# Will this change to a Trainium2 kernel pass its check?

The kernel runs 3 model parts in a row (loftr, wavlm, wan) on the 8 cores of one Trainium2 chip. It is written with Tile and Bass and kept as a source tree under src/, which a build step joins into one file. The check builds it, runs it in the instruction-level simulator with the race detector on, and compares the outputs with a reference. The source before the change passes.

## The change

~~~diff
--- a/src/common/order.py
+++ b/src/common/order.py
@@ -1,7 +1,6 @@
 from src.common.kernel import F32, P
-def stage(k, name):
+def stage(k):
     k.tc.no_sync_barrier()
-    k.stream.at(name)
 def warm(k, n):
     ps = k.spare.tile([P, 512], F32, "warm")
     for _ in range(n):
--- a/src/common/qkv.py
+++ b/src/common/qkv.py
@@ -8,14 +8,16 @@
     _, stationary, kts, t = plain(copy)
     return lambda i, a, n: h[:, a // c : (a + n) // c, i, :], stationary, kts, t
 def feature_tile(k, h, w, col, evacuate):
-    moving, _, kts, t = h
+    (moving, _, kts, t), first = h, None
     for a, n in chunks(t, 512):
         ps = k.banks.tile([P, n], F32, "qk")
         for i in range(kts):
             x = moving(i, a, n)
             out = ps[:] if len(x.shape) == 2 else ps[:].rearrange("p (r c) -> p r c", r=x.shape[1])
-            k.nc.tensor.matmul(out, w[:, i, col : col + P], x, start=i == 0, stop=i == kts - 1)
+            one = k.nc.tensor.matmul(out, w[:, i, col : col + P], x, start=i == 0, stop=i == kts - 1)
+            first = first or one
         evacuate(a, ps)
+    return first
 def values(k, h, w, col, d, bias, out):
     _, stationary, kts, t = h
     wide = d + d // 2
--- a/src/common/stream.py
+++ b/src/common/stream.py
@@ -1,4 +1,5 @@
 from dataclasses import dataclass
+from concourse import mybir
 DEPTH = 5
 @dataclass
 class Load:
@@ -8,16 +9,20 @@
     def __init__(self, k, loads):
         self.k, self.loads, self.count = k, loads, 0
         self.ring = [k.tc.alloc_semaphore(f"stream{i}") for i in range(DEPTH)]
-    def at(self, stage):
+    def at(self, stage, gate=None):
         for load in self.loads:
             if self.k.arena.bufs[load.name].born == stage:
-                self.issue(load)
-    def issue(self, load):
+                self.issue(load, gate)
+                gate = None
+    def issue(self, load, gate=None):
         tile = self.k.tile(load.name)
-        pieces = list(load.pieces(self.k, tile))
-        sem = self.ring[self.count % DEPTH]
+        self.section(load.name, tile, list(load.pieces(self.k, tile)), self.ring[self.count % DEPTH], gate)
         self.count += 1
-        with self.k.tc.tile_critical(name=f"load_{load.name}", done={(sem, 16 * len(pieces)): [tile[:]]}):
+    def section(self, name, tile, pieces, sem, gate=None):
+        with self.k.tc.tile_critical(name=f"load_{name}", done={(sem, 16 * len(pieces)): [tile[:]]}) as section:
+            if gate is not None:
+                info = mybir.DependencyInfo(mybir.DependencyClass.Sync, mybir.DependencyReason.DATA)
+                self.k.tc.add_manual_dep(section, gate.ins.name, info, reason="queue policy")
             for dst, src in pieces:
                 self.k.nc.sync.dma_start(out=dst, in_=src).then_inc(sem, 16)
 
--- a/src/common/tokenmlp.py
+++ b/src/common/tokenmlp.py
@@ -1,15 +1,17 @@
 from src.common.fmnorm import down
 from src.common.kernel import ACT, ALU, F32, P
 def project(k, pairs_of, n_tiles, t, done):
-    per = 512 // t
+    per, first = 512 // t, None
     for a in range(0, n_tiles, per):
         m = min(per, n_tiles - a)
         ps = k.banks.tile([P, m, t], F32, "proj")
         for i in range(m):
             pairs = list(pairs_of(a + i))
             for j, (lhsT, rhs) in enumerate(pairs):
-                k.nc.tensor.matmul(ps[:, i, :], lhsT, rhs, start=j == 0, stop=j == len(pairs) - 1)
+                one = k.nc.tensor.matmul(ps[:, i, :], lhsT, rhs, start=j == 0, stop=j == len(pairs) - 1)
+                first = first or one
         done(a, ps)
+    return first
 def cols(w, kt, n):
     return w[:, kt, n * P : (n + 1) * P]
 def gelu_into(k, pre, hid, bias):
--- a/src/common/vectors.py
+++ b/src/common/vectors.py
@@ -1,30 +1,33 @@
 from src.common.arena import Buf
 from src.common.kernel import BF16, F32, P
-def plan(layer, rows, first, last):
-    return [Buf(f"{layer}_rows", (P, P), BF16, first, first), Buf(f"{layer}_cols", (P, rows), F32, first, last)]
+def plan(layer, rows, first, used, last):
+    return [Buf(f"{layer}_rows", (P, P), BF16, first, used), Buf(f"{layer}_cols", (P, rows), F32, used, last)]
 class Columns:
-    def __init__(self, k, layer, parts, queue="sync"):
-        rows, cols = k.tile(f"{layer}_rows"), k.tile(f"{layer}_cols")
-        k.nc.vector.memset(rows[:], 0.0)
-        top, self.spans, whole_queue = 0, {}, getattr(k.nc, queue)
+    def __init__(self, k, layer, parts):
+        self.k, self.layer, self.spans = k, layer, {}
+        rows, self.cols = k.tile(f"{layer}_rows"), k.tile(f"{layer}_cols")
+        k.nc.gpsimd.memset(rows[:], 0.0)
+        top, loads = 0, []
         for key, pieces in parts:
             end = 0
             for at, n, src in pieces:
                 row, end = top + at // P, max(end, at + n)
                 full = n // P if at % P == 0 else 0
                 if full:
-                    whole_queue.dma_start(out=rows[row : row + full, :], in_=src[0 : full * P].rearrange("(n p) -> n p", p=P))
+                    loads.append((rows[row : row + full, :], src[0 : full * P].rearrange("(n p) -> n p", p=P)))
                 if n % P:
                     tail = src[full * P : n] if full else src
-                    dst = rows[row + full : row + full + 1, at % P : at % P + n % P]
-                    (whole_queue if full else k.nc.sync).dma_start(out=dst, in_=tail.rearrange("(o p) -> o p", o=1))
+                    loads.append((rows[row + full : row + full + 1, at % P : at % P + n % P], tail.rearrange("(o p) -> o p", o=1)))
             self.spans[key] = (top, top + (end + P - 1) // P)
             top = self.spans[key][1]
-        assert top <= cols.shape[1], (layer, top)
-        ps = k.spare.tile([P, P], BF16, f"{layer}_cols")
-        k.nc.tensor.transpose(ps[:, 0:P], rows[:], k.consts.eye)
-        k.nc.vector.tensor_copy(out=cols[:, 0:top], in_=ps[:, 0:top])
-        self.cols = cols
+        self.top = top
+        assert top <= self.cols.shape[1], (layer, top)
+        k.stream.section(f"{layer}_rows", rows, loads, k.tc.alloc_semaphore(f"{layer}_rows"))
+    def turn(self):
+        k, ps = self.k, self.k.spare.tile([P, P], BF16, f"{self.layer}_cols")
+        k.nc.tensor.transpose(ps[:, 0:P], k.tile(f"{self.layer}_rows")[:], k.consts.eye)
+        k.nc.vector.tensor_copy(out=self.cols[:, 0 : self.top], in_=ps[:, 0 : self.top])
+        return self
     def __getitem__(self, key):
         a, b = self.spans[key]
         return self.cols[:, a:b]
--- a/src/loftr/norm.py
+++ b/src/loftr/norm.py
@@ -4,10 +4,9 @@
 from src.common.kernel import ACT, ALU, BF16, P
 from src.common.matmul import transpose
 from src.loftr.config import EPS, HEAD, KT, OWN, T, TAIL, TILES
-def load_own(k):
-    own, x = k.tile("l_own"), k.ins["loftr_x"]
-    k.nc.sync.dma_start(out=own[0:HEAD, :], in_=x[bass.ds(k.pid * HEAD, HEAD), :])
-    k.nc.sync.dma_start(out=own[HEAD:OWN, :], in_=x[bass.ds(k.pid * TAIL + 512, TAIL), :])
+def own_rows(k, tile):
+    x = k.ins["loftr_x"]
+    return [(tile[0:HEAD, :], x[bass.ds(k.pid * HEAD, HEAD), :]), (tile[HEAD:OWN, :], x[bass.ds(k.pid * TAIL + 512, TAIL), :])]
 def residual(k, cols):
     own = k.tile("l_own")
     ps = k.banks.tile([P, KT, OWN], BF16, "own")
--- a/src/loftr/plan.py
+++ b/src/loftr/plan.py
@@ -3,7 +3,8 @@
 from src.common.kernel import BF16, F32, P
 from src.common.stream import Load
 from src.common.vectors import whole
-from src.loftr.config import D, HIDDEN, KT, OWN, T, TILES, WIDE
+from src.loftr.norm import own_rows
+from src.loftr.config import D, HEAD, HIDDEN, KT, OWN, T, TILES, WIDE
 def buffers():
     b = [
         Buf("l_x", (P, TILES, KT * P), BF16, "start", "l.norm"),
@@ -30,16 +31,18 @@
         Buf("l_wdn", (P, HIDDEN // P, KT * P), BF16, "start", "l.mlp"),
         Buf("l_pre", (P, HIDDEN // P, OWN), F32, "l.mlp", "l.mlp"),
         Buf("l_hid", (P, HIDDEN // P, OWN), BF16, "l.mlp", "l.mlp"),
-        Buf("l_y", (P, KT, OWN), BF16, "l.mlp", "w.proj"),
+        Buf("l_y", (P, KT, HEAD), BF16, "l.mlp", "w.proj"),
+        Buf("l_yall", (P, KT, OWN), BF16, "l.mlp", "w.qkv"),
     ]
     b += tokennorm.plan("l_ln", TILES, "l.norm") + attend.plan("l", TILES, D, "l.attn") + fmnorm.plan("l_ln2", KT, OWN, "l.proj")
     b += collect.plan("l", OWN, KT, "l.mlp", "w.proj")
-    return b + vectors.plan("l", 64, "start", "l.mlp")
+    return b + vectors.plan("l", 64, "start", "l.norm", "l.mlp")
 def loads():
     def rows(name):
         return lambda k, t: [(t[:], k.ins[name].rearrange("(kt p) c -> p kt c", p=P))]
     return [
         Load("l_x", lambda k, t: [(t[:, i], k.ins["loftr_x"][i * P : (i + 1) * P, :]) for i in range(TILES)]),
+        Load("l_own", own_rows),
         Load("l_wqkv", lambda k, t: headsplit.weight_pieces(k, t, D, *(k.ins[f"loftr_w_{c}"] for c in "qkv"))),
         Load("l_wo", lambda k, t: headsplit.head_rows(t[0:D], k.ins["loftr_w_o"], D) + headsplit.half_rows(t[D:WIDE], k.ins["loftr_w_o"], D)),
         Load("l_wup", rows("loftr_w_mup")),
@@ -49,5 +52,5 @@
     i = k.ins
     parts = [(c, whole(i[f"loftr_{c}"])) for c in ("g_a", "b_a", "b_o", "g_m", "b_m", "b_mup", "b_mdown")]
     parts += [(c, headsplit.columns(k, i[f"loftr_{c}"], D, "q")) for c in ("b_q", "b_k")]
-    return vectors.Columns(k, "l", parts, "scalar")
+    return vectors.Columns(k, "l", parts)
 
--- a/src/loftr/tail.py
+++ b/src/loftr/tail.py
@@ -10,11 +10,12 @@
     def done(a, ps):
         span = slice(a, a + ps.shape[1])
         k.nc.vector.tensor_tensor(out=x1[:, span, :], in0=ps[:], in1=k.tile("l_res")[:, span, :], op=ALU.add)
-    tokenmlp.project(k, pairs, KT, OWN, done)
+    first = tokenmlp.project(k, pairs, KT, OWN, done)
     fmnorm.layernorm(k, "l_ln2", x1[:], k.tile("l_h2")[:], EPS, cols["g_m"], cols["b_m"])
+    return first
 def mlp(k, cols):
     h, wup, wdn, hid = k.tile("l_h2"), k.tile("l_wup"), k.tile("l_wdn"), k.tile("l_hid")
-    x1, y = k.tile("l_x1"), k.tile("l_y")
+    x1, y, every = k.tile("l_x1"), k.tile("l_y"), k.tile("l_yall")
     k.nc.vector.tensor_tensor(out=x1[:], in0=x1[:], in1=down(cols["b_mdown"], OWN), op=ALU.add)
     tokenmlp.project(
         k,
@@ -23,12 +24,15 @@
     )
     def done(a, ps):
         span = slice(a, a + ps.shape[1])
-        k.nc.vector.tensor_tensor(out=y[:, span, :], in0=ps[:], in1=x1[:, span, :], op=ALU.add)
+        for out, cut in ((y[:, span, :], slice(0, HEAD)), (every[:, span, HEAD:], slice(HEAD, OWN))):
+            k.nc.vector.tensor_tensor(out=out, in0=ps[:, :, cut], in1=x1[:, span, cut], op=ALU.add)
     tokenmlp.project(k, lambda n: ((tokenmlp.cols(wdn, i, n), hid[:, i, :]) for i in range(HIDDEN // P)), KT, OWN, done)
 def hand_over(k):
-    k.exchange.gather(k.tile("w_xT")[:], k.tile("l_y")[:, :, 0:HEAD], "R p k c -> S p R k c")
+    k.exchange.gather(k.tile("w_xT")[:], k.tile("l_y")[:], "R p k c -> S p R k c")
 def output(k):
-    collect(k, "l", k.tile("l_y")[:])
+    every = k.tile("l_yall")
+    k.nc.gpsimd.tensor_copy(out=every[:, :, 0:HEAD], in_=k.tile("l_y")[:])
+    collect(k, "l", every[:])
 def store_output(k):
     store(k, "l", k.outs[0], [(slice(0, 512), slice(0, HEAD)), (slice(512, 640), slice(HEAD, OWN))])
 
--- a/src/schedule.py
+++ b/src/schedule.py
@@ -40,73 +40,73 @@
         wavlm(k)
         wan(k)
 def loftr(k):
+    k.l_cols = cols = l_plan.columns(k)
     k.stream.at("start")
-    l_norm.load_own(k)
-    k.l_cols = cols = l_plan.columns(k)
     value_bias(k, "loftr_b_v", l_plan.D, k.tile("l_bv"))
-    stage(k, "l.norm")
-    l_norm.run(k, cols)
-    stage(k, "l.qkv")
-    k.w_cols = w_plan.columns(k)
+    k.w_cols, k.n_cols = w_plan.columns(k), n_plan.columns(k)
     value_bias(k, "wavlm_b_v", l_plan.D, k.tile("w_bv"))
-    k.n_cols = n_plan.columns(k)
     value_bias(k, "wan_b_v", WAN_D, k.tile("n_bv"))
     k.nc.sync.dma_start(out=k.tile("n_bcv")[:], in_=k.ins["wan_b_cv"].rearrange("(o n) -> o n", o=1))
+    stage(k)
+    l_norm.run(k, cols.turn())
+    stage(k)
     l_attention.project(k, cols)
-    stage(k, "l.attn")
+    stage(k)
     l_attention.run(k)
-    stage(k, "l.proj")
-    l_tail.project(k, cols)
-    stage(k, "l.mlp")
+    stage(k)
+    k.stream.at("l.proj", l_tail.project(k, cols))
+    stage(k)
     l_tail.mlp(k, cols)
     l_tail.hand_over(k)
 def wavlm(k):
-    cols = k.w_cols
-    stage(k, "w.qkv")
+    cols = k.w_cols.turn()
+    k.n_cols.turn()
     l_tail.output(k)
     w_tail.residual(k, cols)
+    n_modulation.silu(k, k.n_cols)
+    stage(k)
+    k.stream.at("w.qkv", w_attention.project(k, cols))
+    stage(k)
+    w_attention.run(k)
+    stage(k)
+    l_tail.store_output(k)
     n_modulation.make(k, k.n_cols)
-    k.tc.no_sync_barrier()
-    w_attention.project(k, cols)
-    stage(k, "w.attn")
-    w_attention.run(k)
-    stage(k, "w.proj")
-    l_tail.store_output(k)
+    stage(k)
+    k.stream.at("w.proj", w_tail.project(k, cols))
+    stage(k)
+    w_tail.mlp(k, cols)
     n_modulation.derive(k, k.n_cols)
-    n_rope.tables(k)
-    k.tc.no_sync_barrier()
-    w_tail.project(k, cols)
-    stage(k, "w.mlp")
-    w_tail.mlp(k, cols)
     n_weights.effective(k)
     n_weights.biases(k, k.n_cols)
     n_tail.first_norm(k)
 def wan(k):
     cols = k.n_cols
-    stage(k, "n.qkv")
+    stage(k)
     w_tail.output(k)
+    stage(k)
+    k.stream.at("n.qkv", n_attention.project(k))
+    n_rope.tables(k)
+    stage(k)
     n_memory.make(k, cols)
-    k.tc.no_sync_barrier()
-    n_attention.project(k)
-    stage(k, "n.rope")
+    stage(k)
+    k.stream.at("n.rope", n_attention.normalize(k))
     n_memory.share(k)
-    n_attention.normalize(k)
-    stage(k, "n.attn")
+    stage(k)
     n_attention.run(k)
-    stage(k, "n.proj")
+    stage(k)
     w_tail.store_output(k)
     n_memory.scale(k)
-    k.tc.no_sync_barrier()
-    n_tail.project(k)
+    stage(k)
+    k.stream.at("n.proj", n_tail.project(k))
     n_tail.queries(k, cols)
-    stage(k, "n.cross")
+    stage(k)
     n_cross.run(k)
-    stage(k, "n.co")
+    stage(k)
     n_tail.output(k, cols)
-    stage(k, "n.up")
+    stage(k)
     n_mlp.up(k, cols)
-    stage(k, "n.down")
+    stage(k)
     n_mlp.down_parts(k)
-    stage(k, "n.out")
+    stage(k)
     n_mlp.finish(k)
 
--- a/src/wan/attention.py
+++ b/src/wan/attention.py
@@ -7,12 +7,13 @@
 def project(k):
     h, w = qkv.gathered(k, k.tile("n_nT"), k.tile("n_nP")), k.tile("n_weff")
     bias, gain, sums = k.tile("n_bias"), k.tile("n_gain"), k.tile("n_sums")
+    firsts = []
     for i in range(4):
         one = slice(i, i + 1)
         def evacuate(a, ps):
             k.nc.scalar.activation(out=k.tile(f"n_sq{i}")[:], in_=ps[:], func=ACT.Square, bias=bias[:, one])
             k.nc.vector.tensor_scalar(out=k.tile(f"n_raw{i}")[:], in0=ps[:], scalar1=bias[:, one], scalar2=gain[:, one], op0=ALU.add, op1=ALU.mult)
-        qkv.feature_tile(k, h, w, i * P, evacuate)
+        firsts.append(qkv.feature_tile(k, h, w, i * P, evacuate))
     for i in (0, 1):
         ps = k.banks.tile([1, T], F32, "sums")
         k.nc.tensor.matmul(ps[:], k.consts.ones[:, 0:1], k.tile(f"n_sq{2 * i}")[:], start=True, stop=False)
@@ -20,13 +21,15 @@
         k.nc.vector.tensor_copy(out=sums[:, i, :], in_=ps[:])
     k.exchange.gather(k.tile("n_sumall")[:], sums[:], "R p i c -> S (R p) i c")
     qkv.values(k, h, w, 4 * D, D, k.tile("n_bveff")[:], k.tile("n_v"))
+    return firsts[0]
 def normalize(k):
-    every, root = k.tile("n_sumall"), k.tile("n_root")
+    every, root, firsts = k.tile("n_sumall"), k.tile("n_root"), []
     for i in (0, 1):
         ps = k.banks.tile([P, T], F32, "root")
-        k.nc.tensor.matmul(ps[:], k.consts.ones8, every[:, i, :], start=True, stop=True)
+        firsts.append(k.nc.tensor.matmul(ps[:], k.consts.ones8, every[:, i, :], start=True, stop=True))
         inv_root(k, root[:, i, :], ps[:], F, EPS)
     rope.turn(k, root)
+    return firsts[0]
 def run(k):
     probs = (k.tile("n_p0"), k.tile("n_p1"))
     for slot in (0, 1):
--- a/src/wan/modulation.py
+++ b/src/wan/modulation.py
@@ -1,8 +1,9 @@
 from src.common.kernel import ACT, ALU, F32, P
 from src.wan.config import GATE1, GATE2, KT, MODS, SCALE1, SCALE2, SHIFT1
+def silu(k, cols):
+    k.nc.scalar.activation(out=k.tile("n_silu")[:], in_=cols["cond"], func=ACT.Silu)
 def make(k, cols):
     w, s, own = k.tile("n_wmod"), k.tile("n_silu"), k.tile("n_modown")
-    k.nc.scalar.activation(out=s[:], in_=cols["cond"], func=ACT.Silu)
     ps = k.spare.tile([P, MODS], F32, "mod")
     for c in range(MODS):
         for i in range(KT):
--- a/src/wan/plan.py
+++ b/src/wan/plan.py
@@ -7,34 +7,34 @@
 QKV = 4 * D + WIDE
 def early():
     return [
-        Buf("n_wmod", (P, KT, MODS * P), BF16, "l.norm", "w.qkv"),
-        Buf("n_silu", (P, KT), BF16, "w.qkv", "w.qkv"),
-        Buf("n_modown", (P, MODS), F32, "w.qkv", "w.qkv"),
-        Buf("n_mod", (P, 8, MODS), F32, "w.qkv", "n.out"),
-        Buf("n_modx", (P, 4, KT), F32, "w.attn", "n.out"),
-        Buf("n_shift", (P, KT), BF16, "w.attn", "w.proj"),
-        Buf("n_mem", (P, KT * P), BF16, "w.qkv", "n.qkv"),
-        Buf("n_memT", (P, KT, P), BF16, "n.qkv", "n.qkv"),
-        Buf("n_wck", (P, KT, GROUP * D), BF16, "w.qkv", "n.qkv"),
-        Buf("n_wcv", (P, KT, GROUP * D), BF16, "w.qkv", "n.qkv"),
-        Buf("n_bcv", (1, GROUP * D), BF16, "start", "n.qkv"),
-        Buf("n_bv", (1, WIDE), BF16, "start", "w.mlp"),
+        Buf("n_wmod", (P, KT, MODS * P), BF16, "l.proj", "w.proj"),
+        Buf("n_silu", (P, KT), BF16, "w.qkv", "w.proj"),
+        Buf("n_modown", (P, MODS), F32, "w.proj", "w.proj"),
+        Buf("n_mod", (P, 8, MODS), F32, "w.proj", "n.out"),
+        Buf("n_modx", (P, 4, KT), F32, "w.proj", "n.out"),
+        Buf("n_shift", (P, KT), BF16, "w.proj", "n.qkv"),
+        Buf("n_mem", (P, KT * P), BF16, "n.qkv", "n.rope"),
+        Buf("n_memT", (P, KT, P), BF16, "n.rope", "n.rope"),
+        Buf("n_wck", (P, KT, GROUP * D), BF16, "n.qkv", "n.rope"),
+        Buf("n_wcv", (P, KT, GROUP * D), BF16, "n.qkv", "n.rope"),
+        Buf("n_bcv", (1, GROUP * D), BF16, "start", "n.rope"),
+        Buf("n_bv", (1, WIDE), BF16, "start", "n.qkv"),
         Buf("n_bveff", (1, WIDE), BF16, "w.mlp", "n.qkv"),
-        Buf("n_ckraw", (P, GROUP, P), F32, "n.qkv", "n.qkv"),
-        Buf("n_cksq", (P, GROUP, P), BF16, "n.qkv", "n.qkv"),
-        Buf("n_ckown", (P, GROUP, P), BF16, "n.qkv", "n.rope"),
-        Buf("n_cvown", (P, GROUP * D), BF16, "n.qkv", "n.rope"),
-        Buf("n_cksum", (1, P), F32, "n.qkv", "n.rope"),
-        Buf("n_ckall", (8, P), F32, "n.qkv", "n.proj"),
+        Buf("n_ckraw", (P, GROUP, P), F32, "n.rope", "n.rope"),
+        Buf("n_cksq", (P, GROUP, P), BF16, "n.rope", "n.rope"),
+        Buf("n_ckown", (P, GROUP, P), BF16, "n.rope", "n.attn"),
+        Buf("n_cvown", (P, GROUP * D), BF16, "n.rope", "n.attn"),
+        Buf("n_cksum", (1, P), F32, "n.rope", "n.attn"),
+        Buf("n_ckall", (8, P), F32, "n.rope", "n.proj"),
         Buf("n_ckr", (P, 2, P), F32, "n.proj", "n.proj"),
-        Buf("n_ck", (P, 8, GROUP, P), BF16, "n.qkv", "n.cross"),
-        Buf("n_cv", (P, 8, GROUP * D), BF16, "n.qkv", "n.cross"),
-        Buf("n_trig", (P, 2, TILES, D // 2), BF16, "w.qkv", "w.proj"),
-        Buf("n_trig2", (P, 2, TILES, D // 2, 2), BF16, "w.proj", "w.proj"),
-        Buf("n_cos", (P, T), BF16, "w.proj", "n.rope"),
-        Buf("n_sin", (P, T), BF16, "w.proj", "n.rope"),
-        Buf("n_wraw", (P, KT, QKV), BF16, "w.attn", "w.mlp"),
-        Buf("n_wtmp", (P, QKV), F32, "w.mlp", "w.mlp"),
+        Buf("n_ck", (P, 8, GROUP, P), BF16, "n.rope", "n.cross"),
+        Buf("n_cv", (P, 8, GROUP * D), BF16, "n.rope", "n.cross"),
+        Buf("n_trig", (P, 2, TILES, D // 2), BF16, "n.qkv", "n.qkv"),
+        Buf("n_trig2", (P, 2, TILES, D // 2, 2), BF16, "n.qkv", "n.qkv"),
+        Buf("n_cos", (P, T), BF16, "n.qkv", "n.rope"),
+        Buf("n_sin", (P, T), BF16, "n.qkv", "n.rope"),
+        Buf("n_wraw", (P, KT, QKV), BF16, "w.proj", "n.qkv"),
+        Buf("n_wtmp", (P, QKV), F32, "w.mlp", "n.qkv"),
         Buf("n_weff", (P, HALF, QKV), BF16, "w.mlp", "n.qkv"),
         Buf("n_bias", (P, 4), F32, "w.mlp", "n.qkv"),
         Buf("n_gain", (P, 4), F32, "w.mlp", "n.qkv"),
@@ -63,10 +63,10 @@
 def tail():
     pairs = HEADS // 2
     return [
-        Buf("n_woA", (D, 8, F), BF16, "w.mlp", "n.proj"),
-        Buf("n_woB", (D // 2, 8, F), BF16, "n.qkv", "n.proj"),
-        Buf("n_wcq", (P, KT, F), BF16, "n.qkv", "n.proj"),
-        Buf("n_wco", (P, KT, F), BF16, "n.rope", "n.co"),
+        Buf("n_woA", (D, 8, F), BF16, "n.rope", "n.proj"),
+        Buf("n_woB", (D // 2, 8, F), BF16, "n.rope", "n.proj"),
+        Buf("n_wcq", (P, KT, F), BF16, "n.rope", "n.proj"),
+        Buf("n_wco", (P, KT, F), BF16, "n.proj", "n.co"),
         Buf("n_res", (P, KT, OWN), F32, "n.qkv", "n.proj"),
         Buf("n_x1", (P, KT, OWN), F32, "n.proj", "n.co"),
         Buf("n_x1b", (P, KT, OWN), BF16, "n.proj", "n.proj"),
@@ -82,8 +82,8 @@
         Buf("n_x2", (P, KT, OWN), F32, "n.co", "n.out"),
         Buf("n_h", (P, KT, OWN), BF16, "n.co", "n.up"),
         Buf("n_hT", (P, SENDS, 8, KT // SENDS, OWN), BF16, "n.co", "n.up"),
-        Buf("n_wup", (P, KT, UP), BF16, "n.cross", "n.up"),
-        Buf("n_wdn", (P, len(UP_TILES), F), BF16, "n.cross", "n.down"),
+        Buf("n_wup", (P, KT, UP), BF16, "n.proj", "n.up"),
+        Buf("n_wdn", (P, len(UP_TILES), F), BF16, "n.proj", "n.down"),
         Buf("n_hid", (P, len(UP_TILES), T), BF16, "n.up", "n.down"),
         Buf("n_part", (P, SENDS, 8, KT // SENDS, OWN), BF16, "n.down", "n.out"),
         Buf("n_parts", (P, SENDS, 8, KT // SENDS, OWN), BF16, "n.down", "n.out"),
@@ -91,7 +91,7 @@
         Buf("n_ysum", (P, KT, OWN), F32, "n.out", "n.out"),
     ] + fmnorm.plan("n_ln1", HALF, OWN, "w.mlp") + fmnorm.plan("n_ln2", KT, OWN, "n.co") + collect.plan("n", OWN, KT, "n.out", "n.out")
 def buffers():
-    return early() + attention() + tail() + vectors.plan("n", 104, "l.qkv", "n.out")
+    return early() + attention() + tail() + vectors.plan("n", 104, "start", "w.qkv", "n.out")
 def loads():
     def rows(name):
         return lambda k, t: [(t[:], k.ins[name].rearrange("(kt p) c -> p kt c", p=P))]
@@ -101,10 +101,10 @@
         return [(t[0:n, i, :], k.ins["wan_w_down"][a : a + n, :]) for i, (a, n) in enumerate(UP_TILES)]
     return [
         Load("n_wmod", rows("wan_w_mod")),
+        Load("n_trig", trig),
         Load("n_mem", lambda k, t: [(t[:], k.ins["wan_mem"][:, :])]),
         Load("n_wck", rows("wan_w_ck")),
         Load("n_wcv", rows("wan_w_cv")),
-        Load("n_trig", trig),
         Load("n_wraw", lambda k, t: headsplit.weight_pieces(k, t, D, *(k.ins[f"wan_w_{c}"] for c in "qkv"))),
         Load("n_woA", lambda k, t: headsplit.head_rows(t[:], k.ins["wan_w_o"], D)),
         Load("n_woB", lambda k, t: headsplit.half_rows(t[:], k.ins["wan_w_o"], D)),
--- a/src/wan/tail.py
+++ b/src/wan/tail.py
@@ -22,7 +22,7 @@
         k.nc.vector.tensor_tensor(out=x1[:, span, :], in0=ps[:], in1=down(gate[:, span], OWN), op=ALU.mult)
         k.nc.vector.tensor_tensor(out=x1[:, span, :], in0=x1[:, span, :], in1=res[:, span, :], op=ALU.add)
         k.nc.scalar.copy(out=k.tile("n_x1b")[:, span, :], in_=x1[:, span, :])
-    tokenmlp.project(k, pairs, KT, OWN, done)
+    return tokenmlp.project(k, pairs, KT, OWN, done)
 def queries(k, cols):
     x, w, raw, sq, r, q = (k.tile(n) for n in ("n_x1b", "n_wcq", "n_cqraw", "n_cqsq", "n_cqr", "n_cq"))
     def done(a, ps):
--- a/src/wavlm/attention.py
+++ b/src/wavlm/attention.py
@@ -7,9 +7,10 @@
         k.nc.vector.tensor_scalar(out=k.tile("w_q")[:], in0=ps[:], scalar1=cols["b_q"], scalar2=SCALE, op0=ALU.add, op1=ALU.mult)
     def k_out(a, ps):
         k.nc.vector.tensor_scalar(out=k.tile("w_k")[:], in0=ps[:], scalar1=cols["b_k"], scalar2=None, op0=ALU.add)
-    qkv.feature_tile(k, h, w, 0, q_out)
+    first = qkv.feature_tile(k, h, w, 0, q_out)
     qkv.feature_tile(k, h, w, 2 * D, k_out)
     qkv.values(k, h, w, 4 * D, D, k.tile("w_bv")[:], k.tile("w_v"))
+    return first
 def run(k):
     q, kk, bias = k.tile("w_q"), k.tile("w_k"), k.tile("w_hankel")
     flip, probs = k.consts.flip, (k.tile("w_p0"), k.tile("w_p1"))
--- a/src/wavlm/plan.py
+++ b/src/wavlm/plan.py
@@ -10,9 +10,9 @@
     b = [
         Buf("w_xT", (P, 8, KT, OWN), BF16, "l.mlp", "w.qkv"),
         Buf("w_xP", (P, KT, T), BF16, "w.qkv", "w.qkv"),
-        Buf("w_wqkv", (P, KT, 4 * D + WIDE), BF16, "l.norm", "w.qkv"),
+        Buf("w_wqkv", (P, KT, 4 * D + WIDE), BF16, "l.proj", "w.qkv"),
         Buf("w_bv", (1, WIDE), BF16, "start", "w.qkv"),
-        Buf("w_hankel", (P, 2, 3 * P), BF16, "l.norm", "w.attn"),
+        Buf("w_hankel", (P, 2, 3 * P), BF16, "l.proj", "w.attn"),
         Buf("w_q", (P, T), BF16, "w.qkv", "w.attn"),
         Buf("w_k", (P, T), BF16, "w.qkv", "w.attn"),
         Buf("w_v", (P, TILES, WIDE + 2), BF16, "w.qkv", "w.attn"),
@@ -20,7 +20,7 @@
         Buf("w_p1", (P, TILES, BLOCK), BF16, "w.attn", "w.attn"),
         Buf("w_send", (WIDE, T), BF16, "w.attn", "w.attn"),
         Buf("w_got", (WIDE, 8, OWN), BF16, "w.attn", "w.proj"),
-        Buf("w_wo", (WIDE, 8, KT * P), BF16, "l.norm", "w.proj"),
+        Buf("w_wo", (WIDE, 8, KT * P), BF16, "l.proj", "w.proj"),
         Buf("w_res", (P, KT, OWN), F32, "w.qkv", "w.proj"),
         Buf("w_x1", (P, KT, OWN), F32, "w.proj", "w.proj"),
         Buf("w_x2", (P, KT, OWN), F32, "w.proj", "w.mlp"),
@@ -31,12 +31,12 @@
         Buf("w_y", (P, KT, OWN), BF16, "w.mlp", "n.proj"),
     ]
     for i in range(UP_PARTS):
-        b.append(Buf(f"w_wup{i}", (P, KT, HIDDEN // UP_PARTS), BF16, "l.norm", "w.mlp"))
+        b.append(Buf(f"w_wup{i}", (P, KT, HIDDEN // UP_PARTS), BF16, "w.qkv", "w.mlp"))
     for i in range(DOWN_PARTS):
-        b.append(Buf(f"w_wdn{i}", (P, HIDDEN // P, KT * P // DOWN_PARTS), BF16, "l.attn", "w.mlp"))
+        b.append(Buf(f"w_wdn{i}", (P, HIDDEN // P, KT * P // DOWN_PARTS), BF16, "w.proj", "w.mlp"))
     b += attend.plan("w", TILES, D, "w.attn") + softmax.plan("w", TILES, "w.attn") + fmnorm.plan("w_ln1", KT, OWN, "w.proj")
     b += fmnorm.plan("w_ln2", KT, OWN, "w.mlp") + collect.plan("w", OWN, KT, "n.qkv", "n.proj")
-    return b + vectors.plan("w", 72, "l.qkv", "w.mlp")
+    return b + vectors.plan("w", 72, "start", "w.qkv", "w.mlp")
 def hankel(k, tile):
     src = k.ins["wavlm_pos_bias"]
     first = BIAS_MID - (2 * P - 1)
--- a/src/wavlm/tail.py
+++ b/src/wavlm/tail.py
@@ -10,12 +10,13 @@
         k.nc.vector.tensor_tensor(out=out[:, span, :], in0=ps[:], in1=res[:, span, :], op=ALU.add)
     return done
 def residual(k, cols):
-    k.nc.vector.tensor_tensor(out=k.tile("w_res")[:], in0=k.tile("l_y")[:, :, 0:OWN], in1=down(cols["b_o"], OWN), op=ALU.add)
+    k.nc.vector.tensor_tensor(out=k.tile("w_res")[:], in0=k.tile("l_y")[:], in1=down(cols["b_o"], OWN), op=ALU.add)
 def project(k, cols):
     got, wo, x1 = k.tile("w_got"), k.tile("w_wo"), k.tile("w_x1")
     pairs = lambda n: ((wo[:, r, n * P : (n + 1) * P], got[:, r, :]) for r in range(8))
-    tokenmlp.project(k, pairs, KT, OWN, added(k, x1, k.tile("w_res")))
+    first = tokenmlp.project(k, pairs, KT, OWN, added(k, x1, k.tile("w_res")))
     fmnorm.layernorm(k, "w_ln1", x1[:], k.tile("w_h")[:], EPS, cols["g_a"], cols["b_a"], wide=k.tile("w_x2")[:])
+    return first
 def mlp(k, cols):
     h, hid, x2, x3 = k.tile("w_h"), k.tile("w_hid"), k.tile("w_x2"), k.tile("w_x3")
     k.nc.vector.tensor_tensor(out=x2[:], in0=x2[:], in1=down(cols["b_down"], OWN), op=ALU.add)
~~~

## Review

The diff issues the loads through explicit stream.at calls and drops the name from stage. How are the kernel, the arena and the streams set up in src/schedule.py?

~~~text
$ cat -n src/schedule.py | sed -n '1,75p'
1	from contextlib import ExitStack
2	from src.common import consts, headsplit
3	from src.common.arena import Arena, Banks
4	from src.common.exchange import Exchange
5	from src.common.kernel import Kernel
6	from src.common.order import stage
7	from src.common.stream import Stream
8	from src.loftr import attention as l_attention
9	from src.loftr import norm as l_norm
10	from src.loftr import plan as l_plan
11	from src.loftr import tail as l_tail
12	from src.wan import attention as n_attention
13	from src.wan import cross as n_cross
14	from src.wan import memory as n_memory
15	from src.wan import mlp as n_mlp
16	from src.wan import modulation as n_modulation
17	from src.wan import plan as n_plan
18	from src.wan import rope as n_rope
19	from src.wan import tail as n_tail
20	from src.wan import weights as n_weights
21	from src.wan.config import D as WAN_D
22	from src.wavlm import attention as w_attention
23	from src.wavlm import plan as w_plan
24	from src.wavlm import tail as w_tail
25	STAGES = ["start", "l.norm", "l.qkv", "l.attn", "l.proj", "l.mlp", "w.qkv", "w.attn", "w.proj", "w.mlp"]
26	STAGES += ["n.qkv", "n.rope", "n.attn", "n.proj", "n.cross", "n.co", "n.up", "n.down", "n.out"]
27	def value_bias(k, name, d, tile):
28	    for at, n, src in headsplit.columns(k, k.ins[name], d, "v"):
29	        k.nc.sync.dma_start(out=tile[0:1, at : at + n], in_=src.rearrange("(o n) -> o n", o=1))
30	def run(tc, ins, outs):
31	    with ExitStack() as stack:
32	        k = Kernel(tc, ins, outs)
33	        bufs = consts.plan("start", "n.out") + l_plan.buffers() + w_plan.buffers() + n_plan.buffers()
34	        k.arena = Arena(k, bufs, STAGES, stack)
35	        k.banks, k.spare = Banks(k.arena, range(0, 6), "m"), Banks(k.arena, (6, 7), "s")
36	        k.stream, k.exchange = Stream(k, l_plan.loads() + w_plan.loads() + n_plan.loads()), Exchange(k)
37	        k.nc.scalar.preload_act_table_set("natural_log_exp_and_others")
38	        k.consts = consts.Consts(k)
39	        loftr(k)
40	        wavlm(k)
41	        wan(k)
42	def loftr(k):
43	    k.stream.at("start")
44	    l_norm.load_own(k)
45	    k.l_cols = cols = l_plan.columns(k)
46	    value_bias(k, "loftr_b_v", l_plan.D, k.tile("l_bv"))
47	    stage(k, "l.norm")
48	    l_norm.run(k, cols)
49	    stage(k, "l.qkv")
50	    k.w_cols = w_plan.columns(k)
51	    value_bias(k, "wavlm_b_v", l_plan.D, k.tile("w_bv"))
52	    k.n_cols = n_plan.columns(k)
53	    value_bias(k, "wan_b_v", WAN_D, k.tile("n_bv"))
54	    k.nc.sync.dma_start(out=k.tile("n_bcv")[:], in_=k.ins["wan_b_cv"].rearrange("(o n) -> o n", o=1))
55	    l_attention.project(k, cols)
56	    stage(k, "l.attn")
57	    l_attention.run(k)
58	    stage(k, "l.proj")
59	    l_tail.project(k, cols)
60	    stage(k, "l.mlp")
61	    l_tail.mlp(k, cols)
62	    l_tail.hand_over(k)
63	def wavlm(k):
64	    cols = k.w_cols
65	    stage(k, "w.qkv")
66	    l_tail.output(k)
67	    w_tail.residual(k, cols)
68	    n_modulation.make(k, k.n_cols)
69	    k.tc.no_sync_barrier()
70	    w_attention.project(k, cols)
71	    stage(k, "w.attn")
72	    w_attention.run(k)
73	    stage(k, "w.proj")
74	    l_tail.store_output(k)
75	    n_modulation.derive(k, k.n_cols)
~~~

Lines 25-38 show one STAGES list, an Arena built over all Buf entries, banks 0-5 and 6-7, and Stream built from every plan's loads. The name born in the diff's stream.at belongs to arena.bufs. How does src/common/arena.py place two buffers, and what orders a later tenant after an earlier one?

~~~text
$ cat -n src/common/arena.py | sed -n '1,75p'
1	from dataclasses import dataclass
2	from concourse import bass, mybir
3	from src.common.kernel import BF16, F32
4	BANKS, BANK_BYTES = 8, 2048
5	SBUF_BYTES = 204 * 1024
6	SIZES = {F32: 4, BF16: 2, mybir.dt.int32: 4}
7	@dataclass
8	class Buf:
9	    name: str
10	    shape: tuple
11	    dtype: object
12	    born: str
13	    dies: str
14	    offset: int = -1
15	    @property
16	    def bytes(self):
17	        n = SIZES[self.dtype]
18	        for d in self.shape[1:]:
19	            n *= d
20	        return (n + 31) // 32 * 32
21	def first_fit(bufs, at):
22	    done = []
23	    for b in bufs:
24	        rivals = [d for d in done if at[d.born] <= at[b.dies] and at[b.born] <= at[d.dies]]
25	        spots = [0] + sorted(d.offset + d.bytes for d in rivals)
26	        b.offset = next(s for s in spots if all(s + b.bytes <= d.offset or d.offset + d.bytes <= s for d in rivals))
27	        done.append(b)
28	    return max(b.offset + b.bytes for b in done)
29	def place(bufs, stages):
30	    at = {s: i for i, s in enumerate(stages)}
31	    assert all(at[b.born] <= at[b.dies] for b in bufs), [b for b in bufs if at[b.born] > at[b.dies]]
32	    area = lambda b: b.bytes * (at[b.dies] - at[b.born] + 1)
33	    keys = [lambda b: -b.bytes, lambda b: -area(b), lambda b: (-(b.bytes // 8192), at[b.born]), lambda b: (-(b.bytes // 8192), -at[b.dies])]
34	    orders = [sorted(bufs, key=key) for key in keys]
35	    best = min(range(len(orders)), key=lambda i: first_fit(orders[i], at))
36	    peak = first_fit(orders[best], at)
37	    assert peak <= SBUF_BYTES, f"the plan needs {peak} bytes"
38	    return peak
39	class Arena:
40	    def __init__(self, k, bufs, stages, stack):
41	        names = [b.name for b in bufs]
42	        assert len(set(names)) == len(names), [n for n in names if names.count(n) > 1]
43	        self.peak = place(bufs, stages)
44	        self.bufs, self.tiles = {b.name: b for b in bufs}, {}
45	        self.pool = stack.enter_context(k.tc.tile_pool(name="arena", bufs=1))
46	        self.psum = stack.enter_context(k.tc.tile_pool(name="banks", bufs=1, space=bass.MemoryType.PSUM))
47	    def tile(self, name):
48	        if name not in self.tiles:
49	            b = self.bufs[name]
50	            self.tiles[name] = self.pool.tile(list(b.shape), b.dtype, name=name, tag=name, offset=b.offset)
51	        return self.tiles[name]
52	class Banks:
53	    def __init__(self, arena, banks, label):
54	        self.arena, self.banks, self.label, self.n = arena, list(banks), label, 0
55	    def tile(self, shape, dtype=F32, what="ps"):
56	        bank = self.banks[self.n % len(self.banks)]
57	        self.n += 1
58	        name = f"{self.label}_{what}_{self.n}"
59	        return self.arena.psum.tile(list(shape), dtype, name=name, tag=name, offset=bank * BANK_BYTES)
~~~

Lines 21-30 give two buffers the same offset only if their stage intervals are disjoint; line 50 passes the offset to pool.tile, and these lines do not show what orders the tenants. The diff puts a gate on the section in src/common/stream.py. How does this file rotate semaphores and counts?

~~~text
$ cat -n src/common/stream.py | sed -n '1,24p'
1	from dataclasses import dataclass
2	DEPTH = 5
3	@dataclass
4	class Load:
5	    name: str
6	    pieces: object
7	class Stream:
8	    def __init__(self, k, loads):
9	        self.k, self.loads, self.count = k, loads, 0
10	        self.ring = [k.tc.alloc_semaphore(f"stream{i}") for i in range(DEPTH)]
11	    def at(self, stage):
12	        for load in self.loads:
13	            if self.k.arena.bufs[load.name].born == stage:
14	                self.issue(load)
15	    def issue(self, load):
16	        tile = self.k.tile(load.name)
17	        pieces = list(load.pieces(self.k, tile))
18	        sem = self.ring[self.count % DEPTH]
19	        self.count += 1
20	        with self.k.tc.tile_critical(name=f"load_{load.name}", done={(sem, 16 * len(pieces)): [tile[:]]}):
21	            for dst, src in pieces:
22	                self.k.nc.sync.dma_start(out=dst, in_=src).then_inc(sem, 16)
~~~

The same hunk of the diff passes done= with a semaphore and a count to tile_critical and reuses each of five ring semaphores. Where does the library define tile_critical, done handling, add_manual_dep and no_sync_barrier?

~~~text
$ grep -rnE 'def tile_critical|done_sem|def add_manual_dep|def no_sync_barrier|done:|done\b.*sem|\bdone=|def alloc_semaphore' lib/concourse
(library or docs, not printed)
~~~

The stream uses five ring semaphores and gives each load a threshold of 16 per piece, at lines 18-22, with no clear there. The grep pointed to tile_critical at lib/concourse/tile_rust.pyi line 849 and no_sync_barrier at line 824. What do they state about waiting, counting, clearing and engine order?

~~~text
$ cat -n lib/concourse/tile_rust.pyi | sed -n '815,894p'
(library or docs, not printed)
~~~

The stub does not state what done= does with counts. The diff moves the call of n_modulation.make and the birth of n_mod to w.proj, and hand_over now sends the whole of l_y. How does Exchange, built at schedule.py line 36, ensure that the destination bytes on another core are free?

~~~text
$ cat -n src/common/exchange.py | sed -n '1,60p'
1	from contextlib import contextmanager
2	from src.common.kernel import EVERY
3	def gathering(dst, src, pattern):
4	    return dst, src, {"repeat": pattern}
5	def scattering(dst, src, pattern):
6	    return dst, src, {"rearrange": pattern}
7	class Round:
8	    def __init__(self, cc):
9	        self.cc, self.n = cc, 0
10	    def send(self, transfer):
11	        dst, src, pattern = transfer
12	        sem = self.cc.sems[self.n]
13	        self.n += 1
14	        inc = self.cc.remote_dma_broadcast_einops(dst, src, remote_sem=sem, **pattern)
15	        self.cc.wait_inc(sem, inc, acquire=[dst])
16	class Exchange:
17	    def __init__(self, k):
18	        self.k = k
19	    @contextmanager
20	    def round(self, dsts):
21	        with self.k.tc.collective(replica_groups=EVERY, shared_outs=list(dsts), sems=len(dsts)) as cc:
22	            yield Round(cc)
23	    def together(self, *transfers):
24	        with self.round([t[0] for t in transfers]) as r:
25	            for t in transfers:
26	                r.send(t)
27	    def gather(self, dst, src, pattern):
28	        self.together(gathering(dst, src, pattern))
29	    def scatter(self, dst, src, pattern):
30	        self.together(scattering(dst, src, pattern))
~~~

Lines 21-22 wrap each exchange in tc.collective with shared_outs; those lines alone do not show how the destination is held back. The diff makes new tile_critical sections with done= for the rows tiles and gives some load sections a gate. What do the pages in docs/ state about done= counts, reuse of a semaphore, shared_outs and bytes at a fixed offset?

~~~text
$ grep -rnE 'done=|shared_outs|offset=|add_manual_dep|no_sync_barrier' docs
(library or docs, not printed)
~~~

The grep pointed to docs/trainium-docs/programming-models/02-tile.md: lines 48 and 87 cover waits at shared offsets and other cores' writes, line 147 says that done= counts from a section's entry, and the text from line 149 on lists the orders that Tile adds and those that the kernel has to give. Which duty, above all for two sections in flight on one ring semaphore or for memset before a section, decides this change?

~~~text
$ cat -n docs/trainium-docs/programming-models/02-tile.md | sed -n '136,182p'
(library or docs, not printed)
~~~

Lines 147-157 of 02-tile.md show that section counts are relative to entry and that a core's own increment of a listed semaphore waits for the count of the section before, so ring reuse stays ordered. In the diff Columns.__init__ takes the cols tile at start although its Buf is born at its used stage. Do the offset rules count such a tile from its allocation or from its first write?

~~~text
$ cat -n docs/trainium-docs/programming-models/02-tile.md | sed -n '46,96p'
(library or docs, not printed)
~~~

Lines 48-58 of 02-tile.md answer that waits follow the first write, so taking a handle early is harmless. The stream.at calls after the change name start, l.proj, w.qkv, w.proj, n.qkv, n.rope and n.proj, and Columns loses its queue argument. Is each weight buffer of the plans born at one of these stages, and who calls Columns or load_own?

~~~text
$ grep -rnE 'Buf\(f?"[lwn]_(w[a-z]|own|x"|xT|hankel|mem"|trig"|y)|Columns\(|load_own|^(D|KT|T|F|OWN|HEAD|TAIL|HIDDEN|WIDE|UP|TILES|GROUP|MODS|HALF|[A-Z_]+, ?[A-Z_, ]*) = ' src
src/wan/config.py:2:T, MEM, D, F, HIDDEN, HEADS = 512, 256, 128, 1536, 4480, 12
src/wan/config.py:3:KT, HALF, TILES, WIDE = F // P, F // P // 2, T // P, D + D // 2
src/wan/config.py:4:EPS, SCALE = 1e-6, 0.088388348
src/wan/config.py:5:OWN = T // CORES
src/wan/config.py:6:MODS = 6 * KT // CORES
src/wan/config.py:7:UP = HIDDEN // CORES
src/wan/config.py:9:GROUP = 3
src/wan/plan.py:10:        Buf("n_wmod", (P, KT, MODS * P), BF16, "l.norm", "w.qkv"),
src/wan/plan.py:16:        Buf("n_mem", (P, KT * P), BF16, "w.qkv", "n.qkv"),
src/wan/plan.py:18:        Buf("n_wck", (P, KT, GROUP * D), BF16, "w.qkv", "n.qkv"),
src/wan/plan.py:19:        Buf("n_wcv", (P, KT, GROUP * D), BF16, "w.qkv", "n.qkv"),
src/wan/plan.py:32:        Buf("n_trig", (P, 2, TILES, D // 2), BF16, "w.qkv", "w.proj"),
src/wan/plan.py:36:        Buf("n_wraw", (P, KT, QKV), BF16, "w.attn", "w.mlp"),
src/wan/plan.py:37:        Buf("n_wtmp", (P, QKV), F32, "w.mlp", "w.mlp"),
src/wan/plan.py:38:        Buf("n_weff", (P, HALF, QKV), BF16, "w.mlp", "n.qkv"),
src/wan/plan.py:66:        Buf("n_woA", (D, 8, F), BF16, "w.mlp", "n.proj"),
src/wan/plan.py:67:        Buf("n_woB", (D // 2, 8, F), BF16, "n.qkv", "n.proj"),
src/wan/plan.py:68:        Buf("n_wcq", (P, KT, F), BF16, "n.qkv", "n.proj"),
src/wan/plan.py:69:        Buf("n_wco", (P, KT, F), BF16, "n.rope", "n.co"),
src/wan/plan.py:85:        Buf("n_wup", (P, KT, UP), BF16, "n.cross", "n.up"),
src/wan/plan.py:86:        Buf("n_wdn", (P, len(UP_TILES), F), BF16, "n.cross", "n.down"),
src/wan/plan.py:90:        Buf("n_y", (P, KT, OWN), BF16, "n.out", "n.out"),
src/wan/plan.py:91:        Buf("n_ysum", (P, KT, OWN), F32, "n.out", "n.out"),
src/wan/plan.py:121:    return vectors.Columns(k, "n", parts)
src/wavlm/config.py:2:T, D, F, HIDDEN, BLOCK = 512, 64, 768, 3072, 256
src/wavlm/config.py:3:KT, TILES, WIDE = F // P, T // P, D + D // 2
src/wavlm/config.py:4:EPS, SCALE = 1e-5, 0.125
src/wavlm/config.py:5:OWN = T // CORES
src/wavlm/plan.py:8:UP_PARTS, DOWN_PARTS = 3, 3
src/wavlm/plan.py:11:        Buf("w_xT", (P, 8, KT, OWN), BF16, "l.mlp", "w.qkv"),
src/wavlm/plan.py:13:        Buf("w_wqkv", (P, KT, 4 * D + WIDE), BF16, "l.norm", "w.qkv"),
src/wavlm/plan.py:15:        Buf("w_hankel", (P, 2, 3 * P), BF16, "l.norm", "w.attn"),
src/wavlm/plan.py:23:        Buf("w_wo", (WIDE, 8, KT * P), BF16, "l.norm", "w.proj"),
src/wavlm/plan.py:31:        Buf("w_y", (P, KT, OWN), BF16, "w.mlp", "n.proj"),
src/wavlm/plan.py:34:        b.append(Buf(f"w_wup{i}", (P, KT, HIDDEN // UP_PARTS), BF16, "l.norm", "w.mlp"))
src/wavlm/plan.py:36:        b.append(Buf(f"w_wdn{i}", (P, HIDDEN // P, KT * P // DOWN_PARTS), BF16, "l.attn", "w.mlp"))
src/wavlm/plan.py:66:    return vectors.Columns(k, "w", parts)
src/schedule.py:44:    l_norm.load_own(k)
src/common/arena.py:4:BANKS, BANK_BYTES = 8, 2048
src/common/headsplit.py:3:GROUP = 3
(54 lines in all)
~~~

The 40 lines shown of 54 cut off the loftr plan, so its births and other load_own callers stay partly open; the births that the diff gives the loaded w_ and n_ weights all meet stream.at names. With n_wup and n_wdn added at n.proj, how many bytes live there?

~~~text
$ cat -n src/wan/plan.py | sed -n '36,97p'
36	        Buf("n_wraw", (P, KT, QKV), BF16, "w.attn", "w.mlp"),
37	        Buf("n_wtmp", (P, QKV), F32, "w.mlp", "w.mlp"),
38	        Buf("n_weff", (P, HALF, QKV), BF16, "w.mlp", "n.qkv"),
39	        Buf("n_bias", (P, 4), F32, "w.mlp", "n.qkv"),
40	        Buf("n_gain", (P, 4), F32, "w.mlp", "n.qkv"),
41	    ]
42	def attention():
43	    b = [
44	        Buf("n_n", (P, HALF, OWN), BF16, "w.mlp", "n.qkv"),
45	        Buf("n_nT", (P, 8, HALF, OWN), BF16, "w.mlp", "n.qkv"),
46	        Buf("n_nP", (P, HALF, T), BF16, "n.qkv", "n.qkv"),
47	        Buf("n_v", (P, TILES, WIDE + 2), BF16, "n.qkv", "n.attn"),
48	        Buf("n_sums", (1, 2, T), F32, "n.qkv", "n.rope"),
49	        Buf("n_sumall", (8, 2, T), F32, "n.qkv", "n.rope"),
50	        Buf("n_root", (P, 2, T), F32, "n.rope", "n.rope"),
51	        Buf("n_sendA", (D, T), BF16, "n.attn", "n.proj"),
52	        Buf("n_sendB", (D // 2, T), BF16, "n.attn", "n.proj"),
53	        Buf("n_gotA", (D, 8, OWN), BF16, "n.attn", "n.proj"),
54	        Buf("n_gotB", (D // 2, 8, OWN), BF16, "n.attn", "n.proj"),
55	        Buf("n_p0", (P, TILES, T), BF16, "n.attn", "n.attn"),
56	        Buf("n_p1", (P, TILES, T), BF16, "n.attn", "n.attn"),
57	    ]
58	    for i in range(4):
59	        b += [Buf(f"n_sq{i}", (P, T), BF16, "n.qkv", "n.qkv"), Buf(f"n_raw{i}", (P, T), BF16, "n.qkv", "n.rope")]
60	        b += [Buf(f"n_c{i}", (P, T), BF16, "n.rope", "n.rope"), Buf(f"n_s{i}", (P, T), BF16, "n.rope", "n.rope")]
61	        b += [Buf(f"n_qk{i}", (P, T), BF16, "n.rope", "n.attn")]
62	    return b + attend.plan("n", TILES, D, "n.attn") + softmax.plan("n", TILES, "n.attn")
63	def tail():
64	    pairs = HEADS // 2
65	    return [
66	        Buf("n_woA", (D, 8, F), BF16, "w.mlp", "n.proj"),
67	        Buf("n_woB", (D // 2, 8, F), BF16, "n.qkv", "n.proj"),
68	        Buf("n_wcq", (P, KT, F), BF16, "n.qkv", "n.proj"),
69	        Buf("n_wco", (P, KT, F), BF16, "n.rope", "n.co"),
70	        Buf("n_res", (P, KT, OWN), F32, "n.qkv", "n.proj"),
71	        Buf("n_x1", (P, KT, OWN), F32, "n.proj", "n.co"),
72	        Buf("n_x1b", (P, KT, OWN), BF16, "n.proj", "n.proj"),
73	        Buf("n_cqraw", (P, KT, OWN), F32, "n.proj", "n.cross"),
74	        Buf("n_cqsq", (P, KT, OWN), BF16, "n.proj", "n.cross"),
75	        Buf("n_cqr", (P, OWN), F32, "n.proj", "n.cross"),
76	        Buf("n_cq", (P, KT, OWN), BF16, "n.proj", "n.cross"),
77	        Buf("n_cmax", (P, pairs), F32, "n.cross", "n.cross"),
78	        Buf("n_csum", (P, pairs), F32, "n.cross", "n.cross"),
79	        Buf("n_cp", (P, pairs, MEM), BF16, "n.cross", "n.cross"),
80	        Buf("n_cpT", (P, pairs, 2, P), BF16, "n.cross", "n.cross"),
81	        Buf("n_cmix", (P, KT, OWN), BF16, "n.cross", "n.co"),
82	        Buf("n_x2", (P, KT, OWN), F32, "n.co", "n.out"),
83	        Buf("n_h", (P, KT, OWN), BF16, "n.co", "n.up"),
84	        Buf("n_hT", (P, SENDS, 8, KT // SENDS, OWN), BF16, "n.co", "n.up"),
85	        Buf("n_wup", (P, KT, UP), BF16, "n.cross", "n.up"),
86	        Buf("n_wdn", (P, len(UP_TILES), F), BF16, "n.cross", "n.down"),
87	        Buf("n_hid", (P, len(UP_TILES), T), BF16, "n.up", "n.down"),
88	        Buf("n_part", (P, SENDS, 8, KT // SENDS, OWN), BF16, "n.down", "n.out"),
89	        Buf("n_parts", (P, SENDS, 8, KT // SENDS, OWN), BF16, "n.down", "n.out"),
90	        Buf("n_y", (P, KT, OWN), BF16, "n.out", "n.out"),
91	        Buf("n_ysum", (P, KT, OWN), F32, "n.out", "n.out"),
92	    ] + fmnorm.plan("n_ln1", HALF, OWN, "w.mlp") + fmnorm.plan("n_ln2", KT, OWN, "n.co") + collect.plan("n", OWN, KT, "n.out", "n.out")
93	def buffers():
94	    return early() + attention() + tail() + vectors.plan("n", 104, "l.qkv", "n.out")
95	def loads():
96	    def rows(name):
97	        return lambda k, t: [(t[:], k.ins[name].rearrange("(kt p) c -> p kt c", p=P))]
~~~

The terms printed for n.proj include six weights at 151680 bytes, n_ck and n_cv 12288, got and send 4096, and seven activation tiles 14080, together below 208896 with small tiles, collect and fragmentation unsummed. In src/loftr/plan.py, named in the diff, are l_own and the loaded weights born at start, and do the moved uses fit the loftr lifetimes?

~~~text
$ cat -n src/loftr/plan.py | sed -n '1,53p'
1	from src.common import attend, collect, fmnorm, headsplit, tokennorm, vectors
2	from src.common.arena import Buf
3	from src.common.kernel import BF16, F32, P
4	from src.common.stream import Load
5	from src.common.vectors import whole
6	from src.loftr.config import D, HIDDEN, KT, OWN, T, TILES, WIDE
7	def buffers():
8	    b = [
9	        Buf("l_x", (P, TILES, KT * P), BF16, "start", "l.norm"),
10	        Buf("l_n", (P, TILES, KT * P), BF16, "l.norm", "l.norm"),
11	        Buf("l_own", (OWN, KT * P), BF16, "start", "l.norm"),
12	        Buf("l_hT", (P, KT, T), BF16, "l.norm", "l.qkv"),
13	        Buf("l_res", (P, KT, OWN), F32, "l.norm", "l.proj"),
14	        Buf("l_wqkv", (P, KT, 2 * D + 2 * D + WIDE), BF16, "start", "l.qkv"),
15	        Buf("l_bv", (1, WIDE), BF16, "start", "l.qkv"),
16	        Buf("l_low", (P, T), F32, "l.qkv", "l.qkv"),
17	        Buf("l_exp", (P, T), F32, "l.qkv", "l.qkv"),
18	        Buf("l_bq1", (P, 2), F32, "l.qkv", "l.qkv"),
19	        Buf("l_q", (P, T), BF16, "l.qkv", "l.attn"),
20	        Buf("l_k", (P, T), BF16, "l.qkv", "l.attn"),
21	        Buf("l_v", (P, TILES, WIDE + 2), BF16, "l.qkv", "l.attn"),
22	        Buf("l_p0", (P, TILES, T), BF16, "l.attn", "l.attn"),
23	        Buf("l_p1", (P, TILES, T), BF16, "l.attn", "l.attn"),
24	        Buf("l_send", (WIDE, 8, OWN), BF16, "l.attn", "l.attn"),
25	        Buf("l_got", (WIDE, 8, OWN), BF16, "l.attn", "l.proj"),
26	        Buf("l_wo", (WIDE, 8, KT * P), BF16, "start", "l.proj"),
27	        Buf("l_x1", (P, KT, OWN), F32, "l.proj", "l.mlp"),
28	        Buf("l_h2", (P, KT, OWN), BF16, "l.proj", "l.mlp"),
29	        Buf("l_wup", (P, KT, HIDDEN), BF16, "start", "l.mlp"),
30	        Buf("l_wdn", (P, HIDDEN // P, KT * P), BF16, "start", "l.mlp"),
31	        Buf("l_pre", (P, HIDDEN // P, OWN), F32, "l.mlp", "l.mlp"),
32	        Buf("l_hid", (P, HIDDEN // P, OWN), BF16, "l.mlp", "l.mlp"),
33	        Buf("l_y", (P, KT, OWN), BF16, "l.mlp", "w.proj"),
34	    ]
35	    b += tokennorm.plan("l_ln", TILES, "l.norm") + attend.plan("l", TILES, D, "l.attn") + fmnorm.plan("l_ln2", KT, OWN, "l.proj")
36	    b += collect.plan("l", OWN, KT, "l.mlp", "w.proj")
37	    return b + vectors.plan("l", 64, "start", "l.mlp")
38	def loads():
39	    def rows(name):
40	        return lambda k, t: [(t[:], k.ins[name].rearrange("(kt p) c -> p kt c", p=P))]
41	    return [
42	        Load("l_x", lambda k, t: [(t[:, i], k.ins["loftr_x"][i * P : (i + 1) * P, :]) for i in range(TILES)]),
43	        Load("l_wqkv", lambda k, t: headsplit.weight_pieces(k, t, D, *(k.ins[f"loftr_w_{c}"] for c in "qkv"))),
44	        Load("l_wo", lambda k, t: headsplit.head_rows(t[0:D], k.ins["loftr_w_o"], D) + headsplit.half_rows(t[D:WIDE], k.ins["loftr_w_o"], D)),
45	        Load("l_wup", rows("loftr_w_mup")),
46	        Load("l_wdn", rows("loftr_w_mdown")),
47	    ]
48	def columns(k):
49	    i = k.ins
50	    parts = [(c, whole(i[f"loftr_{c}"])) for c in ("g_a", "b_a", "b_o", "g_m", "b_m", "b_mup", "b_mdown")]
51	    parts += [(c, headsplit.columns(k, i[f"loftr_{c}"], D, "q")) for c in ("b_q", "b_k")]
52	    return vectors.Columns(k, "l", parts, "scalar")
~~~

All loftr loads are born at start, including l_own at line 11, and the diff's uses of l_y and l_yall fit their stages as printed. Still open are the bodies of collect, rope and memory, the exact SBUF peak, and how add_manual_dep treats the section handle. Does the check bear out that the regrouped loads stay ordered and fit?

## Verdict

1. The change gates later loads on a first matmul, turns the loads of Columns into sections, moves their transposes into turn(), splits l_y and moves buffer lifetimes.
2. Shared bytes: arena.py:24-26 separates buffers whose stages meet. 02-tile.md:48 makes a tile's first write wait for earlier tenants' last use, so the early handle on the cols tiles takes no bytes from a live tile.
3. Counts: 02-tile.md:147 and 157 count from section entry and hold a core's own increments of a listed semaphore back until the section before has reached its count. The five-semaphore ring stays ordered; each rows section has its own semaphore, and its DMAs wait for the memset (line 153).
4. Missing load: the stream.at names cover the births of the loaded tiles in loftr/plan.py:9-30 and the births that the diff gives wavlm and wan weights.
5. Queue order: each gate is a matmul traced before its section, so the dependency points backward. No cycle was found in the lines read; the signature of add_manual_dep was not read.
6. Remote writes: exchange.py:21 lists destinations in shared_outs, one of the places that 02-tile.md:87 names for listing a tile that other cores write.
7. Memory weighs most. At n.proj the six weights take 151680 bytes, n_ck and n_cv 12288, got and send 4096, activations 14080, in sum 182144 of 208896. Small tiles, collect and fragmentation stay open, likely within the rest.
8. The bodies of memory, rope and collect were not read and stay open, weighed as likely harmless. The changed kernel likely passes.

Forecast: passes.

## The check

~~~text
tile_stack_loftr_wavlm_wan.py: 37 modules, 1347 lines
Relative error of output 0 in the simulator: 2.915e-03
Relative error of output 1 in the simulator: 8.245e-03
Relative error of output 2 in the simulator: 7.909e-03
1 passed
~~~

## What the pass rests on

The changed kernel passed, with largest relative error 8.245e-03, so the moved orders and the plan's peak held. The change keeps the rows tiles of wavlm and wan alive from start to w.qkv, where wavlm() calls turn(). What fails when the plan in src/common/vectors.py lets each rows buffer die in its first stage, as before the change?

The change loads w_rows and n_rows at start and reads them only in turn(), called in wavlm(). The rows Buf therefore lives until the used stage, and arena.py:24 keeps buffers of the stages between off its bytes. With death at start, first_fit may put a tile of l.norm, likely l_n, on these bytes. Its first write must wait for the last use of the rows tile (02-tile.md:48), a transpose traced behind later no-sync barriers, which cannot be issued earlier. Tile's scheduler should report a deadlock at the build.

~~~diff
--- a/src/common/vectors.py
+++ b/src/common/vectors.py
@@ -1,7 +1,7 @@
 from src.common.arena import Buf
 from src.common.kernel import BF16, F32, P
 def plan(layer, rows, first, used, last):
-    return [Buf(f"{layer}_rows", (P, P), BF16, first, used), Buf(f"{layer}_cols", (P, rows), F32, used, last)]
+    return [Buf(f"{layer}_rows", (P, P), BF16, first, first), Buf(f"{layer}_cols", (P, rows), F32, used, last)]
 class Columns:
     def __init__(self, k, layer, parts):
         self.k, self.layer, self.spans = k, layer, {}
~~~

Deadlock at the build: Tile's scheduler likely finds a tile of a loftr stage waiting for the release of w_rows or n_rows, whose transpose stands behind a later barrier. No core should run.

~~~text
tile_stack_loftr_wavlm_wan.py: 37 modules, 1347 lines
E   concourse.bass_interp.DeadlockException: Deadlock detected!
E   Tile l_n_233 (needed by I-242, InstTensorScalarPtr from src/common/tokennorm.py:14) is waiting for a slot of tag 'l_n' (without tag= or offset=, a tile's tag is its name) of pool 'arena' (bufs=1); live tiles on the bytes of that tag's free slots: n_rows_196, w_rows_179.
E   If tiles on the same bytes must be live at the same time, give one of them other bytes, for example with offset= or a larger ring window.
Core 0 deadlocked waiting for tile slot l_n_233 (space=SB, bytes=983040, tag=Some("l_n_arena_97")) in I-242
Core 0 deadlocked waiting for tile slot l_n_233 (space=SB, bytes=983040, tag=Some("l_n_arena_97")) in I-248
Core 0 deadlocked waiting for tile slot l_n_233 (space=SB, bytes=983040, tag=Some("l_n_arena_97")) in I-254
Core 0 deadlocked waiting for tile slot l_n_233 (space=SB, bytes=983040, tag=Some("l_n_arena_97")) in I-260
Core 0 deadlocked waiting for tile slot l_n_233 (space=SB, bytes=983040, tag=Some("l_n_arena_97")) in I-266
(cores stuck: [0]; every core's waits and its program are in check.log)
1 failed
~~~

## Why

In src/common/vectors.py the change keeps each rows buffer from its first stage to the stage where turn() reads it, so first_fit in src/common/arena.py keeps l_n off the bytes of w_rows and n_rows. With that life cut to the first stage, the build stopped with a deadlock: l_n waited for a slot while both tiles were live on its bytes, and their transposes are traced in wavlm(), several stage() calls after l_norm.run. This try bears out the lifetime alone; the runs do not isolate the gates, the ring semaphores, the split of l_y or the other moved lifetimes. In these runs, the kernel passed where the declared life of the rows tiles reached their transpose, and Tile's scheduler refused it where that life ended earlier and l_n was placed on the bytes of w_rows and n_rows.

Read before the verdict: src/schedule.py:1-75, src/common/arena.py:1-75, src/common/stream.py:1-24, lib/concourse/tile_rust.pyi:815-894, src/common/exchange.py:1-60, docs/trainium-docs/programming-models/02-tile.md:136-182, docs/trainium-docs/programming-models/02-tile.md:46-96, src/wan/plan.py:36-97, src/loftr/plan.py:1-53.
